# Will this change to a Trainium2 kernel pass its check?

The kernel runs 3 model parts in a row (switch, bloom560, glmedge) on the 8 cores of one Trainium2 chip. It is written with Tile and Bass and kept as a source tree under src/, which a build step joins into one file. The check builds it, runs it in the instruction-level simulator with the race detector on, and compares the outputs with a reference. The source before the change passes.

## The change

~~~diff
--- a/src/bloom560/attention.py
+++ b/src/bloom560/attention.py
@@ -32,18 +32,15 @@
     def sent(self, g, turned):
         out = self.k.a.mix2[64 * (g % 2) : 64 * (g % 2) + 64, :, 64 * (g // 2) : 64 * (g // 2) + 64]
         return out.rearrange("p s (b j) -> p b s j", b=2), turned.rearrange("p (b s j) -> p b s j", b=2, s=8)
-def attention(k, loads, biases):
+def attention(k, biases):
     k.dve.wait(k.nc.scalar, biases)
     k.dve.wait(k.nc.vector, biases)
     one, two = Projection(k, 0, (0, 1, 5, 7)), Projection(k, 1, (3, 1, 1, 3))
     one.project(K)
     one.project(Q)
     one.project(V)
-    def keys():
-        two.project(K, one.ticks[K])
-        k.pe.wait(k.nc.sync, k.pe.n)
-        loads()
     Attention(k, (one, two)).run({
-        1: one.turn, 3: keys, 4: lambda: two.project(Q), 5: lambda: two.project(V, two.ticks[K]), 6: lambda: two.turn(two.ticks[Q]),
+        1: one.turn, 3: lambda: two.project(K, one.ticks[K]), 4: lambda: two.project(Q),
+        5: lambda: two.project(V, two.ticks[K]), 6: lambda: two.turn(two.ticks[Q]),
     })
 
--- a/src/bloom560/outproj.py
+++ b/src/bloom560/outproj.py
@@ -17,7 +17,8 @@
     for lo, hi in HALVES:
         for r in range(8):
             last = nc.tensor.matmul(a.ps[:, lo:hi], a.got2[:, r, :], a.wo2[:, r, lo:hi], start=False, stop=r == 7, skip_group_check=True)
-        ticks.append(k.pe(last))
+            if r == 7 or not ticks:
+                ticks.append(k.pe(last))
     return ticks
 def norm(k, ticks):
     nc, a, pe, v, s, dve, act = k.nc, k.a, k.pe, k.nc.vector, k.nc.scalar, k.dve, k.act
--- a/src/bloom560/sections.py
+++ b/src/bloom560/sections.py
@@ -2,7 +2,7 @@
 from src.common.kernel import ACTF
 from src.common.norm import LN_EXP
 from src.common.order import finished, section
-from src.common.warm import touch, warm
+from src.common.warm import after, touch, warm
 from src.glmedge import front as glm_front
 from src.glmedge import load as glm_load
 from src.glmedge import mlp as glm_mlp
@@ -25,17 +25,19 @@
         pe="ps ident vrows wraw2 ba2 wext2 bx2 wqkv2 zall2_0 zall2_1 vt2 qa2 qb2 k2 p2 pt2 v2 nat2 zeros",
         act="ps zeros bias2 qa2 vt2 v2 s2 negm2 p2 pt2",
         dve="ps cols bias2 qb2 k2 alibi2 negm2 s2 pt2 rec2 nat2 mix2",
-        pool="strip3",
+        pool="strip3 zall2_1 seen",
     ):
         glm_front.constants(k)
-        def loads():
-            load.load_up(k, (2, 7))
-            load.load_row_biases(k)
-            load.load_down(k, range(4))
         touch(k, pe="wqkv2", act="qa2 vt2 v2 p2", dve="k2 qb2 s2 mix2")
         biases = prepare.biases(k)
         warm(k, 3, 8)
-        attention.attention(k, loads, biases)
+        after(k, k.nc.sync, "zall2_1")
+        load.load_up(k, (5, 6))
+        k.dve.wait(k.nc.sync, biases)
+        load.load_up(k, (2, 7))
+        load.load_row_biases(k)
+        load.load_down(k, range(5))
+        attention.attention(k, biases)
 def feed(k):
     nc = k.nc
     with section(
@@ -45,12 +47,12 @@
         dve="g3 g3f w3u",
     ):
         gain = glm_load.load_gain(k)
-        touch(k, pe="wo2 wu2_0 wu2_1 wu2_3 wu2_4 wu2_5 wu2_6 wd2_0 wd2_1", act="hid2", dve="z3 h3t")
+        touch(k, pe="wo2 wu2_0 wu2_3 wu2_5 wu2_6 wu2_2 wu2_7 wd2_0 wd2_1", act="hid2", dve="z3 h3t")
         outproj.begin(k)
         warm(k, 2, 3)
-        ticks = outproj.project(k)
-        k.pe.wait(nc.sync, ticks[0])
-        late = load.load_down(k, range(4, 8))
+        arrived, *ticks = outproj.project(k)
+        k.pe.wait(nc.sync, arrived)
+        late = load.load_down(k, range(5, 8))
         k.pe.wait(nc.sync, ticks[1])
         loaded = glm_load.load_gate_up(k) | {"g": gain}
         ready = outproj.norm(k, ticks)
--- a/src/common/constants.py
+++ b/src/common/constants.py
@@ -13,6 +13,7 @@
     ("ones", [128], BF),
     ("zeros", [512], BF),
     ("same16", [16], BF),
+    ("seen", [2], BF),
 )
 ALL = "ident flip below blocks ones zeros count pos16 counti"
 def build(k):
--- a/src/common/exchange.py
+++ b/src/common/exchange.py
@@ -31,8 +31,9 @@
     through_hbm = every is None
     every = k.nc.dram_tensor(f"{tile.display_name}_all", [8, 128, n], BF) if through_hbm else every
     rows = out[:, :].rearrange("(b r j) f -> b j r f", b=4, r=8)
-    sync.dma_start(out=rows[:, :, 0, :], in_=tile[:])
     def store(blocks):
+        if 0 in blocks:
+            sync.dma_start(out=rows[:, :, 0, :], in_=tile[:])
         for b in blocks:
             part = every[1:, 32 * b : 32 * b + 32, :].rearrange("r j f -> j r f") if through_hbm else every[32 * b : 32 * b + 32, 1:, :]
             sync.dma_start(out=rows[b, :, 1:, :], in_=part)
--- a/src/common/warm.py
+++ b/src/common/warm.py
@@ -12,4 +12,7 @@
             last = eng.activation(column(name), k.a.zeros[:, 0:1], ACTF.Copy) if eng is nc.scalar else eng.memset(column(name), 0.0)
         if names:
             c.wait(eng, c(last))
+def after(k, engine, name):
+    g = k.nc.gpsimd
+    k.pool.wait(engine, k.pool(g.tensor_copy(k.a.seen[0:1, 0:1], k.a.first_column(name)[0:1, :])))
 
--- a/src/glmedge/mlp.py
+++ b/src/glmedge/mlp.py
@@ -20,7 +20,7 @@
 def turn(k):
     nc, a, act = k.nc, k.a, k.act
     ticks = []
-    for half, bank in enumerate((2, 7)):
+    for half, bank in enumerate((5, 6)):
         out = a.bank(bank, dtype=BF)[:, 0:512]
         for t in range(4):
             last = nc.tensor.transpose(out[:, 128 * t : 128 * t + 128], a.x4n[:, 4 * half + t :: KT], a.ident[:])
@@ -36,7 +36,7 @@
             for m in range(first, first + n):
                 out = a.bank(3 + 2 * i + first // 4)[:, 128 * (m % 4) : 128 * (m % 4) + 128]
                 for t in range(KT):
-                    act.wait(nc.tensor, turned[t // 4])
+                    act.wait(nc.tensor, turned[i or t // 4])
                     last = nc.tensor.matmul(out, w[:, 0, t, 128 * m : 128 * m + 128], a.x4[:, t, :], start=t == 0, stop=t == KT - 1)
             tick = pe(last)
             pe.wait(v if i else s, tick)
@@ -47,10 +47,12 @@
                 act.wait(v, gate)
                 ticks.append(dve(v.tensor_tensor(hid[:, lo:hi], a.gate3[:, lo:hi], a.bank(5 + first // 4)[:, 0 : hi - lo], op=ALU.mult)))
     return ticks
+def residual(k):
+    a = k.a
+    for n in range(4):
+        k.nc.tensor.matmul(a.bank(BANKS[n]), a.own3[0:32, :], a.y1b[0:32, 512 * (n % 2) : 512 * (n % 2) + 512], start=True, stop=False)
 def down(k, hid):
     nc, a, pe = k.nc, k.a, k.pe
-    for n in range(4):
-        last = nc.tensor.matmul(a.bank(BANKS[n]), a.own3[0:32, :], a.y1b[0:32, 512 * (n % 2) : 512 * (n % 2) + 512], start=True, stop=False)
     for n in range(4):
         for m in range(FT):
             k.dve.wait(nc.tensor, hid[m // 4])
--- a/src/glmedge/sections.py
+++ b/src/glmedge/sections.py
@@ -10,7 +10,8 @@
     ):
         k.nc.scalar.preload_act_table_set("silu_and_others")
         touch(k, pe="w3g wd3 own3 y1b", act="x4 gate3 part3")
-        warm(k, 3, 14)
+        mlp.residual(k)
+        warm(k, 3, 8)
         turned = mlp.turn(k)
         k.pe.wait(k.nc.sync, k.pe.n)
         warm(k, 3, 3)
--- a/src/switch/experts.py
+++ b/src/switch/experts.py
@@ -34,7 +34,7 @@
         ticks.append(dve(v.tensor_tensor(a.hid1[:, m, 0:SLOTS], a.relu1[:, m % 2, :], out[:, 256 : 256 + SLOTS], op=ALU.mult)))
         next(aside, None)
     return ticks
-def down(k, hid, zeros):
+def down(k, hid, zeros, got):
     nc, a, pe = k.nc, k.a, k.pe
     k.pool.wait(nc.tensor, zeros)
     done = []
@@ -42,6 +42,8 @@
         first, second = a.bank(low)[:, 0 : hi - lo], a.bank(high)[:, 0 : hi - lo]
         for m in range(FT):
             k.dve.wait(nc.tensor, hid[m])
+            if lo == 0 and m % 4 == 0:
+                nc.tensor.wait_ge(*got[m // 4])
             last = nc.tensor.matmul(first, a.hid1[:, m, 0:128], a.w_e_down[:, m, lo:hi], start=m == 0, stop=m == FT - 1)
         pe.wait(nc.scalar, pe(last))
         done.append((k.act, k.act(nc.scalar.copy(a.eo[:, 0, lo:hi], first))))
--- a/src/switch/load.py
+++ b/src/switch/load.py
@@ -14,11 +14,10 @@
             k.stream.load(wo1, wo1[rows, h::2, :], w[head, :, :, :])
 def load_own_tokens(k):
     k.stream.load(k.a.xo, k.a.xo[:], src(k.ins["switch_x"], k.pid_s * (32 * D), (256 * D, 4), (D, 32), (1, D)))
-def load_expert(k):
-    for name, tile in (("gate", k.a.w_e_gate), ("up", k.a.w_e_up), ("down", k.a.w_e_down)):
-        order = "e (k p) f -> p (e k) f" if name == "down" else "e (p k) f -> p (e k) f"
-        w = k.ins[f"switch_w_{name}"][bass.ds(k.pid_s, 1), :, :].rearrange(order, p=128)
-        n = tile.shape[1] // 3
-        for i in range(3):
-            k.stream.load(tile, tile[:, n * i : n * i + n, :], w[:, n * i : n * i + n, :])
+def load_expert(k, name):
+    tile = getattr(k.a, f"w_e_{name}")
+    order = "e (k p) f -> p (e k) f" if name == "down" else "e (p k) f -> p (e k) f"
+    w = k.ins[f"switch_w_{name}"][bass.ds(k.pid_s, 1), :, :].rearrange(order, p=128)
+    n = tile.shape[1] // 3
+    return [k.stream.load(tile, tile[:, n * i : n * i + n, :], w[:, n * i : n * i + n, :]) for i in range(3)]
 
--- a/src/switch/outproj.py
+++ b/src/switch/outproj.py
@@ -12,7 +12,8 @@
     for lo, hi in WIDE:
         for r in range(8):
             last = nc.tensor.matmul(a.ps[:, lo:hi], a.got1[:, r, :], a.wo1[:, r, lo:hi], start=False, stop=r == 7)
-        ticks.append(k.pe(last))
+            if r == 7 or not ticks:
+                ticks.append(k.pe(last))
     return ticks
 def select(k, ticks):
     nc, a, pe, act, dve = k.nc, k.a, k.pe, k.act, k.dve
--- a/src/switch/sections.py
+++ b/src/switch/sections.py
@@ -31,12 +31,11 @@
         load.load_own_tokens(k)
         route.load_gates(k)
         columns.direct(k, a.gm1, "switch_g_m", 6)
-        load.load_expert(k)
+        load.load_expert(k, "gate")
+        load.load_expert(k, "up")
         bloom_load.load_qkv(k, left_out)
         bloom_load.load_vectors(k)
         columns.load_turned(k)
-        bloom_load.load_out_projection(k)
-        bloom_load.load_up(k, (0,))
         k.pool.wait(nc.tensor, ident)
         ready, last = {}, {}
         for i in range(4):
@@ -90,7 +89,10 @@
         k.dve(k.nc.vector.tensor_copy(a.gm1f[:], a.gm1[:]))
         outproj.begin(k)
         touch(k, pe="wo1", act="sent", dve="h1", bank=6)
-        outproj.select(k, outproj.project(k))
+        arrived, *ticks = outproj.project(k)
+        k.pe.wait(k.nc.sync, arrived)
+        bloom_load.load_up(k, (0, 1))
+        outproj.select(k, ticks)
         finished(k, k.act, "sent")
         finished(k, k.dve, "sent")
         route.turn(k, route.receiver(k))
@@ -109,10 +111,12 @@
         ready = experts.compaction(k)
         warm(k, 5, 3)
         k.pe.wait(nc.sync, k.pe.n)
-        bloom_load.load_up(k, (1, 3, 4, 5, 6))
+        got_down = load.load_expert(k, "down")
+        bloom_load.load_out_projection(k)
+        bloom_load.load_up(k, (3, 4))
         aside = prepare.alongside(k)
         hid = experts.gate_up(k, ready, aside)
         for _ in aside:
             pass
-        experts.expand(k, hid, experts.down(k, hid, tail))
+        experts.expand(k, hid, experts.down(k, hid, tail, got_down))
 
~~~

## Review

The change itself moves weight loads, splits load_expert, and adds the tile named seen. This listing is to show which files src/ holds and where the memory layout may be set.

~~~text
$ wc -l src/*
    1 src/NAME
   48 src/bloom560/attention.py
    4 src/bloom560/config.py
   24 src/bloom560/front.py
   36 src/bloom560/load.py
   35 src/bloom560/mlp.py
   51 src/bloom560/outproj.py
   23 src/bloom560/plan.py
   57 src/bloom560/prepare.py
   34 src/bloom560/qkv.py
   68 src/bloom560/sections.py
  206 src/build.py
   40 src/common/arena.py
   16 src/common/columns.py
   43 src/common/constants.py
   44 src/common/exchange.py
   25 src/common/kernel.py
   16 src/common/norm.py
   32 src/common/order.py
   92 src/common/softmax.py
   21 src/common/stream.py
   14 src/common/warm.py
    3 src/glmedge/config.py
   32 src/glmedge/front.py
   13 src/glmedge/load.py
   69 src/glmedge/mlp.py
   16 src/glmedge/plan.py
   22 src/glmedge/sections.py
   29 src/main.py
   32 src/schedule.py
   31 src/switch/attention.py
   12 src/switch/combine.py
    6 src/switch/config.py
   69 src/switch/experts.py
   48 src/switch/fallback.py
   48 src/switch/front.py
   23 src/switch/load.py
   48 src/switch/outproj.py
   43 src/switch/plan.py
   56 src/switch/qkv.py
   70 src/switch/route.py
  117 src/switch/sections.py
 1717 total
~~~

The listing showed src/common/arena.py and three plan.py files. This grep is to show, in full lines, how tiles are placed.

~~~text
$ grep -rnE '^' src/common/arena.py
1:from concourse import mybir
2:BF, F32, I32 = mybir.dt.bfloat16, mybir.dt.float32, mybir.dt.int32
3:SIZE = {BF: 2, F32: 4, I32: 4}
4:BYTES = 210_944
5:W0 = 0
6:WD2, WU2, WO2, WQ2 = 0, 65_536, 131_072, 147_456
7:A0 = 158_208
8:C0 = 206_848
9:def nbytes(free, dtype):
10:    n = SIZE[dtype]
11:    for x in free:
12:        n *= x
13:    return n
14:class Arena:
15:    def __init__(self, tc, *plans):
16:        nc = tc.nc
17:        nc.alloc_sbuf_tensor("arena", [128, BYTES], mybir.dt.uint8)
18:        base = nc.sbuf_base - BYTES
19:        self.plan = {}
20:        for plan in plans:
21:            for name, (offset, free, dtype) in plan.items():
22:                assert name not in self.plan and offset % 32 == 0 and offset + nbytes(free, dtype) <= BYTES, name
23:                self.plan[name] = (offset, free, dtype)
24:                setattr(self, name, nc.alloc_sbuf_tensor_at(name, [128, *free], dtype, offset=base + offset))
25:        self.ps = nc.alloc_psum_tensor("ps", [128, 4096], F32)
26:    def first_column(self, name):
27:        column = getattr(self, name)[:]
28:        while len(column.shape) > 2:
29:            column = column[:, 0]
30:        return column[:, 0:1]
31:    def bank(self, b, n=1, dtype=F32):
32:        view = self.ps[:, 512 * b : 512 * (b + n)]
33:        return view if dtype == F32 else view.bitcast(dtype)
34:def stack(base, *items, end=BYTES):
35:    plan, at = {}, base
36:    for name, free, dtype in items:
37:        plan[name] = (at, free, dtype)
38:        at += -(-nbytes(free, dtype) // 32) * 32
39:    assert at <= end, (items[-1][0], at, end)
40:    return plan
~~~

Arena lines 4 to 8 show fixed bases, with WD2 at 0, WU2 at 65536, WO2 at 131072 and WQ2 at 147456. Where do bloom tiles such as wu2_1 and zall2_1 lie?

~~~text
$ cat -n src/bloom560/plan.py | sed -n '1,23p'
1	from src.common.arena import A0, BF, F32, W0, WD2, WO2, WQ2, WU2, stack
2	PLAN = {
3	    **{f"wd2_{c}": (WD2 + 8192 * c, [4, 1024], BF) for c in range(8)},
4	    **{f"wu2_{c}": (WU2 + 8192 * c, [4096], BF) for c in range(8)},
5	    **stack(WO2, ("wo2", [8, 1024], BF)),
6	    **stack(WQ2, ("wraw2", [3, 6, 128], BF), ("wqkv2", [6, 3, 128], BF), end=A0),
7	    **stack(WU2 + 16_384, ("wext2", [3, 6, 128], BF), end=WU2 + 21_504),
8	    **stack(W0 + 40_960, ("s2", [2, 1024], F32), ("p2", [2, 1024], BF), ("pt2", [2, 1024], BF), end=W0 + 57_344),
9	    **stack(W0 + 57_344, ("alibi2", [2, 1024], F32), end=WU2),
10	    **stack(
11	        A0,
12	        ("y0b", [768], BF), ("z2", [768], BF), ("z2t", [2, 6, 64], BF), ("qa2", [1024], BF), ("qb2", [1024], BF), ("k2", [1024], BF),
13	        ("vt2", [1024], BF), ("v2", [8, 2, 65], BF), ("nat2", [4, 64], BF), end=A0 + 22_016,
14	    ),
15	    **stack(A0 + 22_016, ("zall2_0", [8, 6, 64], BF), ("zall2_1", [8, 6, 64], BF), ("mix2", [8, 128], BF), ("got2", [8, 128], BF)),
16	    **stack(A0 + 22_016, ("hid2", [32, 128], BF), ("h3t", [8, 128], BF), ("z3", [1024], BF)),
17	    **stack(A0 + 38_944, ("y1b", [1024], BF), ("brow2", [2, 1024], BF), end=A0 + 45_088),
18	    **stack(
19	        A0 + 47_136,
20	        ("slope2", [2], BF), ("ga2", [6], BF), ("ba2", [6], BF), ("gx2", [6], BF), ("bx2", [6], BF), ("ga2f", [6], F32), ("gx2f", [6], F32),
21	        ("gm2", [8], BF), ("bm2", [8], BF), ("gm2f", [8], F32), ("bm2f", [8], F32), ("negm2", [16], F32), ("rec2", [8], F32), ("bias2", [4], F32), ("st2", [4, 6], F32), ("mv2", [2], F32), ("shift2", [1], F32), end=A0 + 48_160,
22	    ),
23	}
~~~

Bloom plan lines 3 to 9 place wd2_4 at 32768 up to 40960, s2 from 40960, and wext2 at 81920 inside wu2_2. This read asks how the glmedge plan shares bytes with the bloom weights.

~~~text
$ cat -n src/glmedge/plan.py | sed -n '1,16p'
1	from src.common.arena import A0, BF, F32, WO2, WU2, stack
2	PLAN = {
3	    **stack(WO2, ("w3g", [2, 8, 768], BF), ("w3u", [2, 8, 768], BF), end=A0 + 22_016),
4	    **stack(WU2, ("wd3", [6, 2048], BF)),
5	    **stack(A0 + 22_016, ("part3", [2048], BF), ("parts3", [2048], BF)),
6	    **stack(A0 + 22_016, ("z4", [1024], BF)),
7	    **stack(WU2 + 24_576, ("y2all", [2048], BF), ("y1all", [8, 1024], BF), ("y2b", [2048], BF)),
8	    **stack(A0 + 30_208, ("hid3", [6, 128], BF), ("gate3", [768], F32), ("x4", [8, 128], BF), ("junk3", [512], BF), end=A0 + 38_400),
9	    **stack(A0 + 45_088, ("x4n", [1024], BF)),
10	    **stack(
11	        A0 + 38_400,
12	        ("own3", [128], BF), ("r3", [2], F32), ("g3", [2, 8], BF), ("g3f", [2, 8], F32),
13	        end=A0 + 38_944,
14	    ),
15	    **stack(A0 + 48_160, ("strip3", [240], BF)),
16	}
~~~

This read asks in what order the bloom sections attach their uses, waits and loads in the old form.

~~~text
$ cat -n src/bloom560/sections.py | sed -n '1,68p'
1	from src.bloom560 import attention, front, load, mlp, outproj, prepare
2	from src.common.kernel import ACTF
3	from src.common.norm import LN_EXP
4	from src.common.order import finished, section
5	from src.common.warm import touch, warm
6	from src.glmedge import front as glm_front
7	from src.glmedge import load as glm_load
8	from src.glmedge import mlp as glm_mlp
9	from src.switch import combine
10	def begin(k):
11	    with section(
12	        k, "bloom_norm",
13	        pe="ps comb back_in ident z2 zeros",
14	        act="ps zeros y0b mv2 z2t",
15	        dve="y0b st2 mv2 z2 qa2 qb2 v2",
16	    ):
17	        touch(k, pe="comb", act="z2t", dve="y0b z2")
18	        k.act.wait(k.nc.scalar, k.act(k.nc.scalar.activation(k.a.y0b[:, 767:768], k.a.zeros[:, 0:1], ACTF.Copy)))
19	        front.norm(k, *combine.combine(k))
20	        finished(k, k.dve, "z2t", "ps")
21	        prepare.pad(k)
22	def attend(k):
23	    with section(
24	        k, "bloom_attention",
25	        pe="ps ident vrows wraw2 ba2 wext2 bx2 wqkv2 zall2_0 zall2_1 vt2 qa2 qb2 k2 p2 pt2 v2 nat2 zeros",
26	        act="ps zeros bias2 qa2 vt2 v2 s2 negm2 p2 pt2",
27	        dve="ps cols bias2 qb2 k2 alibi2 negm2 s2 pt2 rec2 nat2 mix2",
28	        pool="strip3",
29	    ):
30	        glm_front.constants(k)
31	        def loads():
32	            load.load_up(k, (2, 7))
33	            load.load_row_biases(k)
34	            load.load_down(k, range(4))
35	        touch(k, pe="wqkv2", act="qa2 vt2 v2 p2", dve="k2 qb2 s2 mix2")
36	        biases = prepare.biases(k)
37	        warm(k, 3, 8)
38	        attention.attention(k, loads, biases)
39	def feed(k):
40	    nc = k.nc
41	    with section(
42	        k, "bloom_mlp",
43	        pe="ps zeros ones brow2 ident y0b got2 wo2 z3 h3t hid2 y1b " + " ".join(f"wd2_{i}" for i in range(8)),
44	        act="ps zeros mv2 shift2 z3 h3t gm2f bm2f hid2 cols r3",
45	        dve="g3 g3f w3u",
46	    ):
47	        gain = glm_load.load_gain(k)
48	        touch(k, pe="wo2 wu2_0 wu2_1 wu2_3 wu2_4 wu2_5 wu2_6 wd2_0 wd2_1", act="hid2", dve="z3 h3t")
49	        outproj.begin(k)
50	        warm(k, 2, 3)
51	        ticks = outproj.project(k)
52	        k.pe.wait(nc.sync, ticks[0])
53	        late = load.load_down(k, range(4, 8))
54	        k.pe.wait(nc.sync, ticks[1])
55	        loaded = glm_load.load_gate_up(k) | {"g": gain}
56	        ready = outproj.norm(k, ticks)
57	        glm_front.own_rows(k)
58	        finished(k, k.dve, "own3")
59	        gelu = mlp.up(k, ready)
60	        finished(k, k.pe, *(f"wu2_{i}" for i in range(8)))
61	        k.pe.wait(nc.sync, k.pe.n)
62	        glm_load.load_down(k)
63	        nc.scalar.preload_act_table_set(LN_EXP)
64	        glm_mlp.fold(k, loaded, "gate", range(8))
65	        done = mlp.down(k, gelu, late)
66	        glm_front.scale(k, *glm_front.round_rows(k, done))
67	        finished(k, k.dve, *"ps st2 mv2 shift2 z3 h3t gm2f bm2f junk3 r3 strip3 w3g z4".split())
68	        glm_mlp.fold(k, loaded, "up", range(8))
~~~

Bloom sections lines 30 to 55 show the old waits. Open hazards: wext2 under wu2_2, own-row DMA under block 0. This read asks which engines read wext2, wraw2 and bx2, and what the tick called biases covers.

~~~text
$ cat -n src/bloom560/prepare.py | sed -n '1,57p'
1	from src.bloom560.config import BIG, KIN
2	from src.common import columns
3	from src.common.arena import BF
4	from src.common.kernel import ACTF, ALU
5	def zero(k):
6	    a, g = k.a, k.nc.gpsimd
7	    for tile in (a.gx2, a.bx2):
8	        g.memset(tile[:], 0.0)
9	    return k.pool(g.memset(a.wext2[:, :, 4:6, :], 0.0))
10	def pad(k):
11	    a, v = k.a, k.nc.vector
12	    v.memset(a.qa2[64:128, :], 0.0)
13	    v.memset(a.qb2[0:64, :], 0.0)
14	    k.dve(v.memset(a.v2[:, :, :, 64:65], 1.0))
15	def alongside(k):
16	    a, g, v, s, pool, dve, act = k.a, k.nc.gpsimd, k.nc.vector, k.nc.scalar, k.pool, k.dve, k.act
17	    ints = a.alibi2[:, 1, :].bitcast(a.counti.dtype)
18	    pool.wait(v, pool(g.iota(ints, pattern=[[1, 1024]], base=-896, channel_multiplier=-1)))
19	    dve.wait(v, dve(v.tensor_scalar_mul(a.alibi2[:, 0, :], ints, a.slope2[:, 0:1])))
20	    yield
21	    scaled = dve(v.tensor_scalar_mul(a.alibi2[:, 1, :], ints, a.slope2[:, 1:2]))
22	    yield
23	    dve.wait(g, scaled)
24	    for h in range(2):
25	        out = a.alibi2[:, h, :]
26	        last = g.affine_select(out=out, in_=out, pattern=[[-1, 1024]], compare_op=ALU.is_ge, fill=-BIG, base=896, channel_multiplier=1)
27	    pool(last)
28	    for f, b in ((a.ga2f, a.ga2), (a.gx2f, a.gx2), (a.gm2f, a.gm2)):
29	        v.tensor_copy(f[:], b[:])
30	    cast = dve(v.tensor_copy(a.bm2f[:], a.bm2[:]))
31	    dve.wait(s, cast)
32	    dve.wait(v, cast)
33	    scaled = None
34	    for t in range(KIN + 1):
35	        if scaled is not None:
36	            act.wait(v, scaled)
37	            out = a.wqkv2[0:43, t - 1, :, :]
38	            dve(v.scalar_tensor_tensor(out, a.wext2[0:43, :, t - 1, :], a.gx2f[0:43, t - 1 : t], out, op0=ALU.mult, op1=ALU.add))
39	        if t < KIN:
40	            scaled = act(s.activation(a.wqkv2[:, t, :, :], a.wraw2[:, :, t, :], ACTF.Copy, scale=a.ga2f[:, t : t + 1]))
41	        yield
42	def biases(k):
43	    nc, a, v, pe, dve = k.nc, k.a, k.nc.vector, k.pe, k.dve
44	    pe.wait(v, pe(columns.turn(k, a.bank(7))))
45	    cols = dve(v.tensor_copy(a.cols[:], a.bank(7).bitcast(BF)[:, 0 : columns.NT]))
46	    dve.wait(nc.tensor, cols)
47	    for m in range(3):
48	        out = a.bank(7)[:, m : m + 1]
49	        for t in range(KIN):
50	            nc.tensor.matmul(out, a.wraw2[:, m, t, :], a.ba2[:, t : t + 1], start=t == 0, stop=False)
51	        for t in range(KIN):
52	            last = nc.tensor.matmul(out, a.wext2[0:43, m, t, :], a.bx2[0:43, t : t + 1], start=False, stop=t == KIN - 1)
53	    pe.wait(v, pe(last))
54	    dve.wait(v, cols)
55	    at = columns.AT["bloom560_b_q"]
56	    dve.wait(v, dve(v.tensor_tensor(a.bias2[:, 0:3], a.bank(7)[:, 0:3], a.cols[:, at : at + 3], op=ALU.add)))
57	    return dve(v.tensor_scalar(a.bias2[:, 3:4], a.bias2[:, 0:1], 0.125, None, op0=ALU.mult))
~~~

Prepare lines 38 and 52 read wext2, both ahead of the biases tick. This read asks where the own-row DMA in exchange stands.

~~~text
$ cat -n src/common/exchange.py | sed -n '1,44p'
1	from concourse import mybir
2	from concourse.replica_groups import get_cc_xor_peer_info
3	from src.common.arena import BF
4	from src.common.kernel import CORES
5	def exchange(k, parts, **pattern):
6	    sent = k.nc.gpsimd.remote_dma_broadcast_local_sem_inc * len(parts)
7	    with k.tc.collective(replica_groups=CORES, shared_outs=[out for out, _ in parts], sems=len(parts) + 1) as cc:
8	        for (out, in_), sem in zip(parts, cc.sems):
9	            inc = cc.remote_dma_broadcast_einops(out, in_, remote_sem=sem, local_sem=cc.sems[-1], **pattern)
10	            cc.wait_inc(sem, inc, acquire=[out])
11	        cc.wait_inc(cc.sems[-1], sent, acquire_for_writing=[in_ for _, in_ in parts], block_collective=True)
12	def on_rank0(k, work):
13	    for arm in k.tc.SwitchCoreId([mybir.EngineType.SP], n=128):
14	        if arm.logical % 8 == 0:
15	            work()
16	def to_rank0(k, part, every, place):
17	    tc = k.tc
18	    with tc.collective(replica_groups=CORES, shared_outs=[every], sems=1, stream=part.tensor.name) as cc:
19	        for arm in tc.SwitchCoreId([mybir.EngineType.Pool], n=128):
20	            rank = arm.logical % 8
21	            if rank:
22	                peer = get_cc_xor_peer_info(arm.logical, rank, node_id_4=arm.node_id_4)
23	                route = dict(pid=peer.peer_pid, routing_id=peer.peer_routing_id, dma_engine_mask=peer.peer_dma_mask)
24	                cc.remote_dma(place(rank), part, remote_sem=cc.sems[0], **route)
25	                continue
26	            cc.wait_entry_barrier(synchronizes=[])
27	            masks = [get_cc_xor_peer_info(arm.logical ^ r, r, node_id_4=arm.node_id_4).peer_dma_mask for r in range(1, 8)]
28	            cc.wait_inc(cc.sems[0], sum(mask.bit_count() for mask in masks), acquire=[every])
29	def rows_to_rank0(k, tile, every, out):
30	    sync, n = k.nc.sync, tile.shape[1]
31	    through_hbm = every is None
32	    every = k.nc.dram_tensor(f"{tile.display_name}_all", [8, 128, n], BF) if through_hbm else every
33	    rows = out[:, :].rearrange("(b r j) f -> b j r f", b=4, r=8)
34	    sync.dma_start(out=rows[:, :, 0, :], in_=tile[:])
35	    def store(blocks):
36	        for b in blocks:
37	            part = every[1:, 32 * b : 32 * b + 32, :].rearrange("r j f -> j r f") if through_hbm else every[32 * b : 32 * b + 32, 1:, :]
38	            sync.dma_start(out=rows[b, :, 1:, :], in_=part)
39	    to_rank0(k, tile[:], every[:, :, :], (lambda rank: every[rank, :, :]) if through_hbm else (lambda rank: every[:, rank, :]))
40	    return store
41	def blocks_to_rank0(k, tile, every, out):
42	    k.nc.sync.dma_start(out=out[0:16, :], in_=tile[0:16, :])
43	    to_rank0(k, tile[0:16, :], every[:, :], lambda rank: every[16 * rank : 16 * rank + 16, :])
44	    on_rank0(k, lambda: k.nc.sync.dma_start(out=out[16:, :], in_=every[16:, :]))
~~~

This read asks in which order the sections, exchanges and stores are called.

~~~text
$ cat -n src/schedule.py | sed -n '1,32p'
1	from src.bloom560 import sections as bloom
2	from src.common.exchange import blocks_to_rank0, exchange, on_rank0, rows_to_rank0
3	from src.glmedge import sections as glm
4	from src.switch import sections as switch
5	from src.switch.fallback import fallback, read_flag
6	HEADS, ROWS = "R p S t -> S p R t", "R (S j) a f -> S (R j) a f"
7	def run(k):
8	    a = k.a
9	    with k.tc.manual_schedule():
10	        switch.attend(k)
11	        exchange(k, [(a.got1[:], a.mix1[:])], rearrange=HEADS)
12	        switch.dispatch(k)
13	        exchange(k, [(a.sent_in[:], a.sent[:])], rearrange=ROWS, sizes=dict(j=16))
14	        flag = read_flag(k)
15	        switch.expert(k)
16	        exchange(k, [(a.back_in[:], a.back[:])], rearrange=ROWS, sizes=dict(j=16))
17	        fallback(k, flag)
18	        bloom.begin(k)
19	        halves = enumerate((a.zall2_0, a.zall2_1))
20	        exchange(k, [(out[:].rearrange("p r k t -> p r (k t)"), a.z2t[:, c, :, :].rearrange("p k t -> p (k t)")) for c, out in halves], repeat="R p f -> S p R f")
21	        bloom.attend(k)
22	        exchange(k, [(a.got2[:], a.mix2[:])], rearrange=HEADS)
23	        store_y0 = rows_to_rank0(k, a.y0b, None, k.outs[0])
24	        bloom.feed(k)
25	        exchange(k, [(a.x4n[:], a.z4[1:32:2, :])], repeat="R j f -> S (R j) f")
26	        store_y1 = rows_to_rank0(k, a.y1b, a.y1all, k.outs[1])
27	        glm.feed(k)
28	        on_rank0(k, lambda: (store_y0(range(4)), store_y1(range(2))))
29	        exchange(k, [(a.parts3[:], a.part3[:])], rearrange="R (S j) f -> S (R j) f", sizes=dict(j=16))
30	        glm.finish(k)
31	        on_rank0(k, lambda: store_y1(range(2, 4)))
32	        blocks_to_rank0(k, a.y2b, a.y2all, k.outs[2])
~~~

Exchange line 34 moved into store, and schedule line 28 calls store_y0(range(4)) after glm.feed; y0b starts at A0 (158208), inside w3u at 155648 to 180224. This read asks how load_gate_up fills w3u.

~~~text
$ cat -n src/glmedge/load.py | sed -n '1,13p'
1	def load_gain(k):
2	    st, a, g = k.stream, k.a, k.ins["glmedge_g_m"]
3	    return [st.load(a.g3, a.g3[:, h, :], g[1024 * h : 1024 * h + 1024].rearrange("(p k) -> p k", p=128)) for h in range(2)]
4	def load_gate_up(k):
5	    st, a, got = k.stream, k.a, {}
6	    for name, tile in (("gate", a.w3g), ("up", a.w3u)):
7	        w = k.ins[f"glmedge_w_{name}"][:, :].rearrange("(h p k) f -> h p k f", h=2, p=128)
8	        got[name] = [st.load(tile, tile[:, h, :, :], w[h, :, :, :]) for h in range(2)]
9	    return got
10	def load_down(k):
11	    w = k.ins["glmedge_w_down"][:, :].rearrange("(k p) f -> p k f", p=128)
12	    for i in range(0, 6, 2):
13	        k.stream.load(k.a.wd3, k.a.wd3[:, i : i + 2, :], w[:, i : i + 2, :])
~~~

This grep asks which pages speak of stale, overwritten or uninitialized reads.

~~~text
$ grep -rnE '[Ss]tale|overwritten|[Uu]ninit|never written|another tensor|other tensor|belongs to|unwritten|clobber' docs
(library or docs, not printed)
~~~

Among the lines of the docs grep are 170, 180 and 437 of docs/trainium-docs/programming-models/02-tile.md. Which lines of that page handle tensors placed with alloc_sbuf_tensor_at over each other, and reads of them?

~~~text
$ grep -rnE 'alloc_sbuf_tensor_at|overlap|newer tensor|wrong tensor|reads? .*(last|other) writ|not written|released' docs/trainium-docs/programming-models/02-tile.md
(library or docs, not printed)
~~~

The last result held line 154 of 02-tile.md, which is on aliases: tensors that alloc_sbuf_tensor_at placed on shared bytes under different names. These lines are to show how late reads of aliases behave.

~~~text
$ cat -n docs/trainium-docs/programming-models/02-tile.md | sed -n '140,190p'
(library or docs, not printed)
~~~

The late y0b store is issued after the code that fills w3u, so it likely reads newer bytes.

## Verdict

1. The change delays some weight loads and brings others forward, splits load_expert, moves residual, and moves the own-row DMA (exchange.py line 34) into store.
2. Before, rows_to_rank0 (schedule.py line 23) read y0b ahead of bloom.feed. Now store_y0(range(4)), schedule.py line 28, reads it after glm.feed.
3. y0b starts at A0 = 158208 and takes 768 x 2 = 1536 bytes. w3g starts at 131072 and w3u follows it, each 2 x 8 x 768 x 2 = 24576 bytes, so w3u covers 155648 to 180224. bloom.feed loads w3u (sections.py line 55) and folds it (line 68). The late store comes after both, so it reads the bytes of w3u. This likely fires and weighs most.
4. wext2 lies in wu2_2; prepare.py lines 38 and 52, which read it, precede the biases tick on which sync now waits: closed.
5. wd2_4 ends at 40960, where s2 starts: closed.
6. Open: the bytes left for seen, the effect of the touch without wu2_1 and wu2_4, and the fallback's memory, none of which was traced; likely harmless.
7. The lines read do not show whether a detector or the comparison reports step 3; as a read of bytes now another tensor's, it is likely a bad read.

Forecast: bad read.

## The check

~~~text
tile_stack_switch_bloom560_glmedge.py: 40 modules, 1566 lines
E   concourse.bass_interp.WorkerFailure: Worker process crashed during simulation: 1 (exit code 1)
E   Worker 1 raised RuntimeError: Attempt to read data for sbuf tensor timed_kernel/y0b_204 (id: 117) accessed memory that's potentially conflicting with
E     - timed_kernel/w3u_240 (debug: Some(OpDebugInfo(OpDebugInfoData { op_name: None, tensorizer_id: None, filename: Some("tile_stack_switch_bloom560_glmedge.py"), lineno: Some(27), bass_funcname: Some("common_arena__Arena.__init__"), kernel_name: Some("test_tile_stack_switch_bloom560_glmedge:timed_kernel"), 
E    [len(self.mem_ids) = 170]
E   caused by RuntimeError: in instruction I-3570: OpDebugInfo(OpDebugInfoData { op_name: None, tensorizer_id: None, filename: Some("tile_stack_switch_bloom560_glmedge.py"), lineno: Some(161), bass_funcname: Some("common_exchange__rows_to_rank0.<locals>.store"), kernel_name: Some("test_tile_stack_switch_bloom560_glmedge:timed_kernel"), 
1 failed
~~~

## Finding the cause

The check reported a read of y0b conflicting with w3u, raised in store of rows_to_rank0, which answers that step 3 fired as a bad read. What does rows_to_rank0 look like in the changed source, and which tile goes through HBM?

~~~text
$ cat -n src/common/exchange.py | sed -n '29,46p'
29	def rows_to_rank0(k, tile, every, out):
30	    sync, n = k.nc.sync, tile.shape[1]
31	    through_hbm = every is None
32	    every = k.nc.dram_tensor(f"{tile.display_name}_all", [8, 128, n], BF) if through_hbm else every
33	    rows = out[:, :].rearrange("(b r j) f -> b j r f", b=4, r=8)
34	    def store(blocks):
35	        if 0 in blocks:
36	            sync.dma_start(out=rows[:, :, 0, :], in_=tile[:])
37	        for b in blocks:
38	            part = every[1:, 32 * b : 32 * b + 32, :].rearrange("r j f -> j r f") if through_hbm else every[32 * b : 32 * b + 32, 1:, :]
39	            sync.dma_start(out=rows[b, :, 1:, :], in_=part)
40	    to_rank0(k, tile[:], every[:, :, :], (lambda rank: every[rank, :, :]) if through_hbm else (lambda rank: every[:, rank, :]))
41	    return store
42	def blocks_to_rank0(k, tile, every, out):
43	    k.nc.sync.dma_start(out=out[0:16, :], in_=tile[0:16, :])
44	    to_rank0(k, tile[0:16, :], every[:, :], lambda rank: every[16 * rank : 16 * rank + 16, :])
45	    on_rank0(k, lambda: k.nc.sync.dma_start(out=out[16:, :], in_=every[16:, :]))
~~~

Exchange lines 34 to 36 hold the own-row DMA inside store for both tiles; every is None, and the path is through HBM, for y0b at schedule.py line 23, while y1b passes y1all. Does an early own-row store for the HBM case alone cure the read?

The message names a read of y0b that finds bytes of w3u, raised in store of rows_to_rank0. The change put the own-row DMA under "if 0 in blocks" (exchange.py lines 35 and 36), so it starts when schedule.py line 28 calls store_y0(range(4)), after bloom.feed and glm.feed. y0b starts at 158208 and ends at 158208 + 1536 = 159744; w3u covers 155648 to 180224. bloom.feed loads and folds w3u before that DMA, so core 0 finds bytes of w3u there instead of y0b. Before the change the DMA was issued at line 23, ahead of bloom.feed. y1b, at A0 + 38944 to A0 + 40992, meets no tile of the glmedge plan, so its own rows can stay deferred.

~~~diff
--- a/src/common/exchange.py
+++ b/src/common/exchange.py
@@ -31,8 +31,10 @@
     through_hbm = every is None
     every = k.nc.dram_tensor(f"{tile.display_name}_all", [8, 128, n], BF) if through_hbm else every
     rows = out[:, :].rearrange("(b r j) f -> b j r f", b=4, r=8)
+    if through_hbm:
+        sync.dma_start(out=rows[:, :, 0, :], in_=tile[:])
     def store(blocks):
-        if 0 in blocks:
+        if 0 in blocks and not through_hbm:
             sync.dma_start(out=rows[:, :, 0, :], in_=tile[:])
         for b in blocks:
             part = every[1:, 32 * b : 32 * b + 32, :].rearrange("r j f -> j r f") if through_hbm else every[32 * b : 32 * b + 32, 1:, :]
~~~

The own rows of y0b leave before bloom.feed and the load of w3u waits for that DMA as for an alias, so the conflicting read likely disappears. The deferred y1b store likely reads intact bytes, and the check likely passes.

~~~text
tile_stack_switch_bloom560_glmedge.py: 40 modules, 1568 lines
Relative error of output 0 in the simulator: 4.050e-03
Relative error of output 1 in the simulator: 6.743e-03
Relative error of output 2 in the simulator: 7.995e-03
1 passed
~~~

The fix was run again with one part left out at a time (lines of the changed kernel):
- src/common/exchange.py:34: needed; without it: E   AssertionError: relative error 3.533294e-01 > 2e-2 in output 0
- src/common/exchange.py:35: needed; without it: E   concourse.bass_interp.WorkerFailure: Worker process crashed during simulation: 1 (exit code 1)

## Why

The change to src/common/exchange.py moved the own-row DMA of rows_to_rank0 into store, so the one for y0b was issued from line 28 of src/schedule.py, after bloom.feed and glm.feed. y0b occupies 158208 to 159744, inside w3u (155648 to 180224), which bloom.feed loads and folds. The first check named y0b, w3u and store. The patch issues y0b's own-row DMA in rows_to_rank0 and excludes it from store; that run passed. With the exclusion alone left out, a worker crashed again, though the printed line names no tile; with the early DMA alone left out, output 0 had relative error 0.353.

To carry away: the own-row DMA of y0b held where it was issued before bloom.feed loaded w3u over those bytes, and failed where it was issued after.

Read before the verdict: src/bloom560/plan.py:1-23, src/glmedge/plan.py:1-16, src/bloom560/sections.py:1-68, src/bloom560/prepare.py:1-57, src/common/exchange.py:1-44, src/schedule.py:1-32, src/glmedge/load.py:1-13, docs/trainium-docs/programming-models/02-tile.md:140-190.
